# Will this change to a Trainium2 kernel pass its check?

The kernel runs 3 model parts in a row (tinyllama, hgrn, minicpm2) on the 8 cores of one Trainium2 chip. It is written with Tile and Bass and kept as a source tree under src/, which a build step joins into one file. The check builds it, runs it in the instruction-level simulator with the race detector on, and compares the outputs with a reference. The source before the change passes.

## The change

~~~diff
--- a/src/common/arena.py
+++ b/src/common/arena.py
@@ -3,6 +3,7 @@
 F32, BF16 = mybir.dt.float32, mybir.dt.bfloat16
 EPS = 1e-6
 RA, RB, RC, RD = (24576 * i for i in range(4))
+RAT, RBT, RDT = RA + 23040, RB + 23040, RD + 15360
 RXS, RX = 4, 6144
 RX0 = 4 * 24576
 TXR = RX0 + RXS * RX
@@ -12,28 +13,31 @@
 W0 = Y0 + 12288
 E0 = W0 + 16896
 C0 = E0 + 8448
-BYTES = C0 + 12928
+Z0 = C0 + 12928
+BYTES = Z0 + 1280
+HT, WT = H0 + 12288, W0 + 13824
 TABLE = {
     "rx": (RX0, [128, RXS, 3072], BF16),
     "txr": (TXR, [128, 4608], BF16),
     "t_qkv": (RA, [128, 16, 384], BF16),
-    "t_kv": (RD, [128, 2, 16, 64], BF16),
     "t_o": (RA + 12288, [128, 16, 256], BF16),
     "t_gate": (RB, [128, 16, 704], BF16),
     "t_up": (RC, [128, 16, 704], BF16),
+    "t_kv": (RD, [128, 2, 16, 64], BF16),
     "t_down": (RD, [128, 6, 2048], BF16),
-    "h_yuf": (RB, [128, 3, 12, 192], BF16),
-    "h_o": (RB + 13824, [96, 2, 1536], BF16),
-    "h_gate": (RC, [128, 12, 512], BF16),
-    "h_up": (RC + 12288, [128, 12, 512], BF16),
-    "h_down": (RD, [128, 4, 1536], BF16),
-    "m_kraw": (RA, [128, 5, 24, 64], BF16),
-    "m_qkv": (RA + 15360, [128, 12, 320], BF16),
-    "m_up": (RA, [128, 12, 480], BF16),
-    "m_v": (RB, [128, 5, 24, 64], BF16),
-    "m_o": (RB + 15360, [64, 3, 1536], BF16),
-    "m_gate": (RD + 12288, [128, 12, 480], BF16),
-    "m_down": (RC, [128, 4, 1536], BF16),
+    "h_yuf": (RA, [128, 3, 12, 192], BF16),
+    "h_o": (RA + 13824, [96, 2, 1536], BF16),
+    "h_gate": (H0, [128, 12, 512], BF16),
+    "h_up": (Y0, [128, 12, 512], BF16),
+    "h_down": (X0, [128, 4, 1536], BF16),
+    "m_kraw": (RB, [128, 24, 5, 64], BF16),
+    "m_qkv": (RB + 15360, [128, 12, 320], BF16),
+    "kT": (RC, [128, 12, 640], BF16),
+    "m_o": (RC + 15360, [64, 3, 1536], BF16),
+    "m_v": (RD, [128, 24, 5, 64], BF16),
+    "m_gate": (RA, [128, 12, 480], BF16),
+    "m_up": (RA + 11520, [128, 12, 480], BF16),
+    "m_down": (RB, [128, 4, 1536], BF16),
     "xt": (X0, [128, 3, 2048], BF16),
     "hT": (H0, [128, 16, 384], BF16),
     "junk": (Y0, [128, 2048], BF16),
@@ -52,7 +56,7 @@
     "tu": (W0 + 12288, [128, 2, 192], F32),
     "x1": (W0 + 13824, [128, 2, 384], F32),
     "rxa": (W0 + 3072, [128, 2304], BF16),
-    "hx": (Y0, [128, 2, 12, 192], BF16),
+    "hx": (RDT, [128, 2, 12, 192], BF16),
     "zf": (W0, [96, 2, 192], F32),
     "tf": (W0 + 1536, [96, 2, 192], F32),
     "keep": (W0 + 3072, [96, 2, 192], F32),
@@ -60,7 +64,7 @@
     "trail": (W0 + 6144, [96, 2, 2, 192], F32),
     "zy": (W0 + 9216, [96, 2, 192], F32),
     "ty": (W0 + 10752, [96, 2, 192], F32),
-    "ts": (Y0 + 9216, [96, 2, 2, 192], BF16),
+    "ts": (RAT, [96, 2, 2, 192], BF16),
     "raw2": (E0, [128, 2, 3, 96], BF16),
     "own2": (E0 + 1152, [128, 2, 3, 96], F32),
     "own2g": (E0 + 3456, [128, 2, 3, 96], F32),
@@ -93,36 +97,35 @@
     "rb": (C0 + 9824, [128, 2, 192], F32),
     "sq": (C0 + 11360, [128, 384], BF16),
     "diag": (C0 + 12128, [96, 2, 96], F32),
-    "xr": (X0, [128, 8, 72], F32),
-    "x3": (X0 + 2304, [128, 288], BF16),
-    "h3": (X0 + 2880, [128, 288], BF16),
-    "x4": (X0 + 3456, [128, 288], F32),
-    "qkv3": (X0 + 4608, [24, 5, 64], F32),
-    "new3": (X0 + 5888, [24, 5, 64], BF16),
-    "rope3": (X0 + 6528, [24, 4, 128], F32),
-    "qblk": (X0 + 8576, [128, 940], BF16),
-    "p3": (X0 + 10464, [72, 641], BF16),
-    "tg3": (Y0, [128, 96], F32),
-    "th3": (Y0 + 384, [128, 96], F32),
-    "tw3": (Y0 + 768, [128, 96], F32),
-    "tu3": (Y0 + 1152, [128, 96], F32),
-    "hid3": (Y0 + 1536, [128, 4, 24], BF16),
-    "tx3": (Y0 + 1728, [128, 2, 288], BF16),
-    "pT3": (Y0 + 2880, [128, 5, 72], BF16),
-    "pick": (Y0 + 3616, [24, 72], BF16),
-    "vexp": (Y0 + 3776, [72, 128], BF16),
-    "diag3": (Y0 + 4032, [72, 72], BF16),
-    "mixT": (Y0 + 4192, [64, 3, 24], BF16),
-    "knew": (Y0 + 4352, [128, 12], BF16),
-    "trig3": (Y0 + 4384, [24, 2, 32], BF16),
-    "top3": (Y0 + 4512, [72, 3], F32),
-    "r3": (Y0 + 4544, [24, 4], F32),
-    "diag24": (Y0 + 4576, [24, 24], F32),
-    "rb24": (Y0 + 4672, [128, 2, 24], F32),
-    "sq3": (Y0 + 4864, [128, 288], BF16),
-    "y2": (Y0 + 5440, [128, 288], BF16),
-    "rows2": (Y0 + 6016, [24, 1536], BF16),
-    "kT": (H0, [128, 12, 640], BF16),
+    "xr": (RDT, [128, 8, 72], F32),
+    "x3": (RDT + 2304, [128, 288], BF16),
+    "h3": (RDT + 2880, [128, 288], BF16),
+    "x4": (RDT + 3456, [128, 288], F32),
+    "qkv3": (RDT + 4608, [24, 5, 64], F32),
+    "rows2": (RDT + 4608, [24, 1536], BF16),
+    "new3": (RDT + 5888, [24, 5, 64], BF16),
+    "rope3": (RDT + 6560, [24, 4, 128], F32),
+    "qblk": (WT, [128, 940], BF16),
+    "pT3": (WT + 1888, [128, 5, 72], BF16),
+    "mixT": (WT + 2624, [64, 3, 24], BF16),
+    "pick": (WT + 2784, [24, 72], BF16),
+    "p3": (HT, [72, 641], BF16),
+    "tg3": (HT + 1312, [128, 96], F32),
+    "th3": (HT + 1696, [128, 96], F32),
+    "tw3": (HT + 2080, [128, 96], F32),
+    "tu3": (HT + 2464, [128, 96], F32),
+    "hid3": (HT + 2848, [128, 4, 24], BF16),
+    "tx3": (RBT, [128, 2, 288], BF16),
+    "vexp": (RBT + 1152, [72, 128], BF16),
+    "sq3": (Z0, [128, 288], BF16),
+    "y2": (Z0, [128, 288], BF16),
+    "diag3": (Z0 + 576, [72, 72], BF16),
+    "knew": (Z0 + 736, [128, 12], BF16),
+    "trig3": (Z0 + 768, [24, 2, 32], BF16),
+    "top3": (Z0 + 896, [72, 3], F32),
+    "r3": (Z0 + 928, [24, 4], F32),
+    "diag24": (Z0 + 960, [24, 24], F32),
+    "rb24": (Z0 + 1056, [128, 2, 24], F32),
 }
 def open_all(nc, base, psum):
     m = SimpleNamespace(ps=psum)
--- a/src/common/consts.py
+++ b/src/common/consts.py
@@ -32,15 +32,17 @@
     pool.wait_ge(k.s.vz, 3)
     for h in range(2):
         pool.tensor_tensor(out=m.parity[:, h : h + 1], in0=m.diag[0:8, h, 0:1], in1=m.diag[0:8, h, 1:2], op=ALU.add).then_inc(cst, 1)
-def vectors(k, nd):
+def first(k):
     nc, m, s = k.nc, k.m, k.s
-    nc.scalar.dma_start(out=m.g0[:], in_=k.ins["tinyllama_g_a"][:].rearrange("(p k) -> p k", p=128)).then_inc(s.vin, 16)
+    nc.scalar.dma_start(out=m.g0[:], in_=k.ins["tinyllama_g_a"][:].rearrange("(p k) -> p k", p=128)).then_inc(s.g0, 16)
     nc.scalar.wait_ge(s.vz, 1)
     for key, (row, rows) in VEC.items():
         v = k.ins[key]
         nc.scalar.dma_start(out=m.vraw[row : row + rows, 0 : v.shape[0] // rows], in_=v[:].rearrange("(r n) -> r n", r=rows)).then_inc(s.vin, 16)
-    nc.tensor.wait_ge(s.cst, READY)
-    nc.tensor.wait_ge(s.vin, 16 * (len(VEC) + 1))
+def vectors(k, nd):
+    nc, m, s = k.nc, k.m, k.s
+    nc.tensor.wait_ge(s.vin, 16 * len(VEC))
+    nc.tensor.wait_ge(s.eD, nd - 2)
     pt = bank(m, nd % 3, BF16)[:, 0:64]
     nc.tensor.transpose(pt, m.vraw[:], m.ident[0:64, 0:64]).then_inc(s.fD, 1)
     nc.vector.wait_ge(s.fD, nd + 1)
--- a/src/common/ffn.py
+++ b/src/common/ffn.py
@@ -11,11 +11,13 @@
     nc, m, s = k.nc, k.m, k.s
     tok = rb[0].shape[1]
     def step(q):
-        (*weights, n), (j, i) = pairs[q // 2], divmod(q, 2)
+        (*weights, n, loaded), (j, i) = pairs[q // 2], divmod(q, 2)
         u, w = u0 + j, (u0 + j) % 2
         def fill(t):
             for wait in ready if q == 0 else ():
                 nc.tensor.wait_ge(*wait)
+            if i == 0 and loaded:
+                nc.tensor.wait_ge(*loaded)
             nc.tensor.wait_ge(s.eD, t - 2)
             for b in range(nb):
                 op = nc.tensor.matmul(bank(m, t % 3)[0:n, 0:tok], weights[i](b), x(b), start=b == 0, stop=b == nb - 1)
--- a/src/common/sems.py
+++ b/src/common/sems.py
@@ -1,9 +1,9 @@
 from types import SimpleNamespace
 from src.common.arena import RXS
-LDS = 16
+LDS = 18
 NAMES = (
     *("fD", "eD", "fA", "eA"),
-    *("cst", "vz", "vin", "cred"),
+    *("cst", "vz", "vin", "g0", "cred"),
     *("trig", "own", "kv", "sq", "ms", "rstd", "rope", "mx", "rcp", "nm", "pv", "mixed"),
     *("pay", "sqd", "powd", "dgd", "th", "tw", "hid"),
     *("hx", "tf", "rec", "ts", "ownd"),
--- a/src/common/stream.py
+++ b/src/common/stream.py
@@ -1,4 +1,4 @@
-DMAS = (4, 4, 4, 4, 4, 5, 4, 4, 4, 4, 4, 4, 5, 4, 4, 4)
+DMAS = (4, 4, 4, 4, 4, 4, 4, 4, 4, 4, 4, 4, 4, 4, 4, 4, 4, 4)
 def fetch(k, n, parts, *after):
     sp = k.nc.sync
     assert len(parts) == DMAS[n]
--- a/src/hgrn/feed.py
+++ b/src/hgrn/feed.py
@@ -3,9 +3,9 @@
 def hidden(k, c, u, piece, rb):
     m, s = k.m, k.s
     rx = exchange.view(k, piece, 288)
-    pairs = [(*[lambda b, t=t, j=j: t[:, b, 128 * j : 128 * j + 128] for t in (m.h_gate, m.h_up)], 128) for j in range(STEPS)]
+    pairs = [(*[lambda b, t=t, j=j: t[:, b, 128 * j : 128 * j + 128] for t in (m.h_gate, m.h_up)], 128, None) for j in range(STEPS)]
     hid = lambda j: m.hid[:, j, 192 * c : 192 * c + 192]
-    ready = [exchange.arrived(k, piece), stream.loaded(k, 9)]
+    ready = [exchange.arrived(k, piece), stream.loaded(k, 8), stream.loaded(k, 9)]
     return ffn.hidden(k, u, pairs, lambda b: block(rx, b), NB, (m.rb[:, c], lambda: (s.eA, rb())), hid, ready)
 def down(k, c, nd, na, u, sent, turns=TURNS):
     m, s = k.m, k.s
@@ -18,7 +18,7 @@
     rx = exchange.view(k, piece, 288)
     x = lambda b: rx[:, 2 * (b // 3) + 1, 96 * (b % 3) + 72 : 96 * (b % 3) + 96]
     gate, up = (lambda b, j, t=t: t[:, b, 128 * j : 128 * j + 128] for t in (m.h_gate, m.h_up))
-    nd = ffn.thin(k, nd, 0, NB, x, gate, up, (m.rb[:, 1, 168:192], (s.eA, rb)), [exchange.arrived(k, piece), stream.loaded(k, 9)])
+    nd = ffn.thin(k, nd, 0, NB, x, gate, up, (m.rb[:, 1, 168:192], (s.eA, rb)), [exchange.arrived(k, piece), stream.loaded(k, 8), stream.loaded(k, 9)])
     weights = lambda i, b: m.h_down[:, i, 128 * b : 128 * b + 128]
     return ffn.thin_sums(k, nd, STEPS, lambda i: m.hid3[:, i, :], weights, m.tx3[:, 0], [(s.tn, 3), stream.loaded(k, 10)])
 
--- a/src/hgrn/gates.py
+++ b/src/hgrn/gates.py
@@ -23,7 +23,7 @@
     def fill(q, w):
         def write(t):
             if q == 0:
-                nc.tensor.wait_ge(*stream.loaded(k, 7))
+                nc.tensor.wait_ge(*stream.loaded(k, 6))
             nc.tensor.wait_ge(s.eD, t - 2)
             for i in range(2):
                 for b in range(NB):
--- a/src/hgrn/mix.py
+++ b/src/hgrn/mix.py
@@ -4,6 +4,6 @@
     m, s = k.m, k.s
     weights = lambda i, b: m.h_o[:, i, 128 * b : 128 * b + 128]
     parts = m.txr[:, 2304 * c : 2304 * c + 2304]
-    ready = [(s.ts, c + 1), stream.loaded(k, 8)]
+    ready = [(s.ts, c + 1), stream.loaded(k, 7)]
     return ffn.down(k, nd, na, TURNS, 2, lambda i: m.ts[:, c, i, :], weights, lambda p: unit_place(parts, p), ready, sent)
 
--- a/src/hgrn/plan.py
+++ b/src/hgrn/plan.py
@@ -5,17 +5,18 @@
     m, ins = k.m, k.ins
     w = [blocks(ins[f"hgrn_w_{x}"], 0, 12) for x in "yuf"]
     parts = [(m.h_yuf[:, 2], w[2]), (m.h_yuf[:, 1], w[1]), *halves(m.h_yuf[:, 0], ins["hgrn_w_y"], 12)]
-    stream.fetch(k, 7, parts, *after)
+    stream.fetch(k, 6, parts, *after)
 def o(k):
     w = k.ins["hgrn_w_o"]
-    stream.fetch(k, 8, [(k.m.h_o[:, i, 768 * h : 768 * h + 768], w[96 * i : 96 * i + 96, 768 * h : 768 * h + 768]) for i in range(2) for h in range(2)])
-def gate_up(k):
-    stream.fetch(k, 9, halves(k.m.h_gate, k.ins["hgrn_w_mgate"], 12) + halves(k.m.h_up, k.ins["hgrn_w_mup"], 12))
+    stream.fetch(k, 7, [(k.m.h_o[:, i, 768 * h : 768 * h + 768], w[96 * i : 96 * i + 96, 768 * h : 768 * h + 768]) for i in range(2) for h in range(2)])
+def gate_up(k, *after):
+    stream.fetch(k, 8, stream.quarters(k.m.h_gate, k.ins["hgrn_w_mgate"], 12), *after)
+    stream.fetch(k, 9, stream.quarters(k.m.h_up, k.ins["hgrn_w_mup"], 12))
 def down(k, *after):
     stream.fetch(k, 10, stream.quarters(k.m.h_down, k.ins["hgrn_w_mdown"], 4), *after)
 def own(k, c, rx, arrived):
-    sp = k.nc.sync
-    sp.wait_ge(*arrived)
-    src = rx.rearrange("p s (j t) -> p (s j) t", j=2)[:, bass.ds((k.pid // 2) * 3, 3), bass.ds((k.pid % 2) * 96, 96)]
-    sp.dma_start(out=k.m.raw2[:, c], in_=src).then_inc(k.s.raw[c], 16)
+    q, pid = k.nc.scalar, k.pid_act
+    q.wait_ge(*arrived)
+    src = rx.rearrange("p s (j t) -> p (s j) t", j=2)[:, bass.ds((pid // 2) * 3, 3), bass.ds((pid % 2) * 96, 96)]
+    q.dma_start(out=k.m.raw2[:, c], in_=src).then_inc(k.s.raw[c], 16)
 
--- a/src/main.py
+++ b/src/main.py
@@ -10,7 +10,7 @@
     return {**t_config.SHARDS, **h_config.SHARDS, **m_config.SHARDS}
 def tile_stack_tinyllama_hgrn_minicpm2_kernel(tc, ins, outs):
     nc = tc.nc
-    k = SimpleNamespace(nc=nc, tc=tc, ins=ins, pid=nc.sync.partition_id(), s=sems.open_all(tc))
+    k = SimpleNamespace(nc=nc, tc=tc, ins=ins, pid=nc.sync.partition_id(), pid_act=nc.scalar.partition_id(), s=sems.open_all(tc))
     y0d = [nc.dram_tensor(f"y0d{c}", [8, 96, 512], BF16) for c in range(2)]
     y1d = [nc.dram_tensor(f"y1d{c}", [8, 96, 384], BF16) for c in range(2)]
     base = (nc.sbuf_base + 31) // 32 * 32
--- a/src/minicpm2/attend.py
+++ b/src/minicpm2/attend.py
@@ -46,13 +46,14 @@
     nc.tensor.wait_ge(s.m3, 5)
     nc.tensor.wait_ge(s.eD, nd)
     nc.tensor.wait_ge(s.eA, expanded)
-    nc.tensor.wait_ge(*stream.loaded(k, 12))
+    nc.tensor.wait_ge(*stream.loaded(k, 13))
     nc.tensor.matmul(ps, m.vexp[:], m.diag3[:], start=True, stop=False, skip_group_check=True)
     for j in range(PAIRS):
         for i in range(BLK):
-            last = j == PAIRS - 1 and i == BLK - 1
-            w = m.m_v[:, i, 2 * j : 2 * j + 2, :].rearrange("p b e -> p (b e)")
-            op = nc.tensor.matmul(ps[:, 6 * j : 6 * j + 6], w, m.pT3[:, i, 6 * j : 6 * j + 6], start=False, stop=last, skip_group_check=True)
+            for half in range(2):
+                at = 6 * j + 3 * half
+                out = ps[64 * half : 64 * half + 64, at : at + 3]
+                op = nc.tensor.matmul(out, m.m_v[:, 2 * j + half, i, :], m.pT3[:, i, at : at + 3], start=False, stop=i == BLK - 1, skip_group_check=True)
     op.then_inc(s.fD, 1)
     view = ps.rearrange("p (j h g) -> p h g j", h=2, g=G)
     nc.vector.wait_ge(s.fD, nd + 1)
--- a/src/minicpm2/feed.py
+++ b/src/minicpm2/feed.py
@@ -6,17 +6,17 @@
 def output(k, nd, mixed):
     m, s = k.m, k.s
     weights = lambda i, b: m.m_o[:, i, 128 * b : 128 * b + 128]
-    return ffn.thin_sums(k, nd, G, lambda i: m.mixT[:, i, :], weights, m.tx3[:, 1], [(s.eD, mixed), stream.loaded(k, 13)])
+    return ffn.thin_sums(k, nd, G, lambda i: m.mixT[:, i, :], weights, m.tx3[:, 1], [(s.eD, mixed), stream.loaded(k, 14)])
 def hidden(k, nd, rb):
     nc, m, s = k.nc, k.m, k.s
     x = lambda b: m.h3[:, 24 * b : 24 * b + 24]
     gate, up = (lambda b, j, t=t: t[:, b, HIDDEN[j] : HIDDEN[j] + 128] for t in (m.m_gate, m.m_up))
-    ready = [(s.m3, 6), stream.loaded(k, 11), stream.loaded(k, 14)]
+    ready = [(s.m3, 6), stream.loaded(k, 15), stream.loaded(k, 16)]
     nd = ffn.thin(k, nd, 1, NB, x, gate, up, (m.rb24[:, 0], (s.eA, rb)), ready)
     nc.vector.wait_ge(s.tn, 6)
     nc.vector.memset(m.hid3[0:32, 3, :], 0.0).then_inc(s.m3, 1)
     weights = lambda i, b: m.m_down[:, i, 128 * b : 128 * b + 128]
-    return ffn.thin_sums(k, nd, 4, lambda i: m.hid3[:, i, :], weights, m.tx3[:, 0], [(s.m3, 8), stream.loaded(k, 15)], (s.sent3, 16))
+    return ffn.thin_sums(k, nd, 4, lambda i: m.hid3[:, i, :], weights, m.tx3[:, 0], [(s.m3, 8), stream.loaded(k, 17)], (s.sent3, 16))
 def close(k, nd):
     nc, m, s = k.nc, k.m, k.s
     v = nc.vector
--- a/src/minicpm2/keys.py
+++ b/src/minicpm2/keys.py
@@ -6,10 +6,11 @@
 def pair(k, j, na):
     nc, m, s = k.nc, k.m, k.s
     pt = bank(m, 3 + na % 3, BF16)[:, 0:640]
-    nc.tensor.wait_ge(*stream.loaded(k, 5))
+    nc.tensor.wait_ge(*stream.loaded(k, 11))
     nc.tensor.wait_ge(s.eA, na - 2)
     for i in range(BLK):
-        op = nc.tensor.transpose(pt[:, 128 * i : 128 * i + 128], m.m_kraw[:, i, 2 * j : 2 * j + 2, :].rearrange("p b e -> p (b e)"), m.ident[:])
+        for half in range(2):
+            op = nc.tensor.transpose(pt[64 * half : 64 * half + 64, 128 * i : 128 * i + 128], m.m_kraw[:, 2 * j + half, i, :], m.ident[:])
     op.then_inc(s.fA, 1)
     nc.scalar.wait_ge(s.fA, na + 1)
     nc.scalar.activation(out=m.kT[:, j, :], in_=pt, func=ACTF.Copy).then_inc(s.eA, 1)
--- a/src/minicpm2/plan.py
+++ b/src/minicpm2/plan.py
@@ -5,25 +5,25 @@
     for i, key in enumerate(("cos", "sin")):
         k.nc.sync.dma_start(out=k.m.trig3[:, i], in_=k.ins[f"minicpm2_{key}"][0:1, :].to_broadcast([24, 32])).then_inc(k.s.trig3, 16)
 def _past(tile, past):
-    rows = past[:, 0, :, :].rearrange("b (p k) e -> p k b e", k=BLK)
-    return [(tile[:, i], rows[:, i]) for i in range(BLK)]
+    rows = past[:, 0, :, :].rearrange("b (p k) e -> p b (k e)", k=BLK)
+    flat = tile[:].rearrange("p b k e -> p b (k e)")
+    return [(flat[:, 6 * i : 6 * i + 6], rows[:, 6 * i : 6 * i + 6]) for i in range(4)]
 def keys(k, *after):
-    stream.fetch(k, 5, _past(k.m.m_kraw, k.ins["minicpm2_k_past"]), *after)
+    stream.fetch(k, 11, _past(k.m.m_kraw, k.ins["minicpm2_k_past"]), *after)
 def qkv(k):
     m, ins = k.m, k.ins
     parts = halves(m.m_qkv[:, :, 0:192], ins["minicpm2_w_q"], 12)
     parts += [(m.m_qkv[:, :, at : at + 64], blocks(ins[f"minicpm2_{key}"], 0, 12)) for at, key in ((192, "w_k"), (256, "w_v"))]
-    stream.fetch(k, 6, parts)
-def gate(k):
-    stream.fetch(k, 11, quarters(k.m.m_gate, k.ins["minicpm2_w_gate"], 12))
+    stream.fetch(k, 12, parts)
 def values(k, *after):
-    stream.fetch(k, 12, _past(k.m.m_v, k.ins["minicpm2_v_past"]), *after)
+    stream.fetch(k, 13, _past(k.m.m_v, k.ins["minicpm2_v_past"]), *after)
 def o(k):
     w = k.ins["minicpm2_w_o"][:, :].rearrange("(g e) n -> e g n", g=3)
-    stream.fetch(k, 13, [(k.m.m_o[:, :, 384 * i : 384 * i + 384], w[:, :, 384 * i : 384 * i + 384]) for i in range(4)])
-def up(k, *after):
-    stream.fetch(k, 14, quarters(k.m.m_up, k.ins["minicpm2_w_up"], 12), *after)
+    stream.fetch(k, 14, [(k.m.m_o[:, :, 384 * i : 384 * i + 384], w[:, :, 384 * i : 384 * i + 384]) for i in range(4)])
+def gate_up(k, *after):
+    stream.fetch(k, 15, quarters(k.m.m_gate, k.ins["minicpm2_w_gate"], 12), *after)
+    stream.fetch(k, 16, quarters(k.m.m_up, k.ins["minicpm2_w_up"], 12))
 def down(k, *after):
     w = k.ins["minicpm2_w_down"]
-    stream.fetch(k, 15, [(k.m.m_down[:, i], w[at : at + 128, :]) for i, at in enumerate(HIDDEN)], *after)
+    stream.fetch(k, 17, [(k.m.m_down[:, i], w[at : at + 128, :]) for i, at in enumerate(HIDDEN)], *after)
 
--- a/src/minicpm2/project.py
+++ b/src/minicpm2/project.py
@@ -7,7 +7,7 @@
     nc, m, s = k.nc, k.m, k.s
     ps = bank(m, nd % 3)[0:24, 0:320]
     nc.tensor.wait_ge(s.m3, 1)
-    nc.tensor.wait_ge(*stream.loaded(k, 6))
+    nc.tensor.wait_ge(*stream.loaded(k, 12))
     nc.tensor.wait_ge(s.eD, nd - 2)
     for b in range(NB):
         op = nc.tensor.matmul(ps, m.h3[:, 24 * b : 24 * b + 24], m.m_qkv[:, b, :], start=b == 0, stop=b == NB - 1)
--- a/src/schedule.py
+++ b/src/schedule.py
@@ -22,10 +22,13 @@
     t_plan.qkv(k)
     t_plan.small(k)
     t_plan.o(k)
-    t_plan.gate_up(k)
-    e0 = consts.vectors(k, 0)
+    t_plan.gate_up(k, 0)
+    t_plan.gate_up(k, 1)
+    consts.first(k)
     embed.pack(k)
+    e0 = 0
     nd, na = embed.run(k, e0), 0
+    nd = consts.vectors(k, nd)
     seen, exped, turned = {}, {}, {}
     def step(u):
         nonlocal nd, na
@@ -48,7 +51,6 @@
             seen[t - 1] = nd
     nd = project.flip(k, 2, nd)
     seen[2] = nd
-    t_plan.down(k, (s.kv, 34), exchange.arrived(k, 1))
     for u in range(15):
         step(u)
         if u == 10:
@@ -90,8 +92,12 @@
         exchange.gather(k, 2 + c, m.txp[:, c], s.sent[c])
         exchange.let_go(k, c)
         sums(c, 192, 2, 1 + c, 0)()
-    m_plan.keys(k, (s.fD, nd))
-    m_plan.qkv(k)
+    t_plan.gate_up(k, 2, exchange.arrived(k, 3))
+    t_plan.down(k, (s.kv, 34))
+    h_plan.gates(k, (s.fD, nd))
+    h_plan.o(k)
+    h_plan.gate_up(k, exchange.arrived(k, 1))
+    h_plan.down(k)
     def key(j):
         def run():
             nonlocal na
@@ -113,15 +119,10 @@
         pool.wait_ge(s.eA, na)
         exchange.scatter(k, 4 + c, m.txr[:, 0:3072].rearrange("p (s f) -> p s f", s=8), s.sentr[0])
         exchange.let_go(k, 2 + c)
-    downed = na
-    for j in range(12):
-        key(j)()
-    turned = na
-    h_plan.gates(k, (s.fD, gated))
-    h_plan.o(k)
-    h_plan.gate_up(k)
-    h_plan.down(k, (s.fA, downed))
-    m_plan.gate(k)
+    m_plan.keys(k, (s.fD, gated))
+    m_plan.qkv(k)
+    m_plan.values(k, (s.fA, na), exchange.arrived(k, 7))
+    m_plan.o(k)
     gates.biases(k)
     for c in range(2):
         gates.gain(k, c, exchange.view(k, 6 + c, 384), exchange.arrived(k, 6 + c))
@@ -136,7 +137,9 @@
         nd = pipeline.run(nd, steps)
         if c == 0:
             sums(1, 192, 2, 4, 16)()
-        merge.prepare(k, c)
+            for j in range(12):
+                key(j)()
+            turned = na
     for c in range(2):
         nd, na = h_mix.run(k, c, nd, na, (s.sentr[0], 32))
         pool.wait_ge(s.eD, nd)
@@ -146,13 +149,13 @@
         exchange.let_go(k, 6 + c)
     nd0, na0 = nd, na
     for c in range(2):
+        merge.prepare(k, c)
         nd = pipeline.run(nd, [merge.mixed(k, c, 8 + c, 48, summed, 2 + c)])
         sums(c, 96, 3, 5 + c, 32)()
     merge.residual(k, nd)
-    m_plan.values(k, (s.fA, na0), (s.eD, nd0))
-    m_plan.o(k)
     m_plan.small(k)
-    m_plan.up(k, (s.eA, turned))
+    m_plan.gate_up(k, (s.fA, na0), (s.eD, nd0), exchange.arrived(k, 11))
+    m_plan.down(k)
     enter.clear(k)
     steps = h_feed.hidden(k, 0, u, 10, rb(0))
     steps[2:2] = [root(0, 48, None, 1536, 4)]
@@ -173,7 +176,6 @@
     flipped, expanded = nd, na
     m_attend.scores(k, [(s.eD, flipped), (s.eA, turned)])
     nd = pipeline.run(nd, steps[4:], 0)
-    m_plan.down(k, (s.fD, nd))
     m_attend.softmax(k)
     nd = m_attend.turn(k, nd)
     nd = m_attend.mix(k, nd, expanded)
--- a/src/tinyllama/embed.py
+++ b/src/tinyllama/embed.py
@@ -1,5 +1,6 @@
 from concourse import mybir
 from src.common.arena import BF16, EPS, bank
+from src.common.consts import READY
 from src.tinyllama.config import D
 ALU, ACTF = mybir.AluOpType, mybir.ActivationFunctionType
 def pack(k):
@@ -9,6 +10,8 @@
         nc.gpsimd.tensor_copy(out=m.t_qkv[:, :, 256 + 64 * i : 320 + 64 * i], in_=m.t_kv[:, i]).then_inc(s.kv, 1)
 def run(k, nd):
     nc, m, s = k.nc, k.m, k.s
+    nc.tensor.wait_ge(s.cst, READY)
+    nc.vector.wait_ge(s.g0, 16)
     for t in range(3):
         nc.scalar.wait_ge(s.xin[t], 16)
         nc.scalar.wait_ge(s.sq, t)
--- a/src/tinyllama/feed.py
+++ b/src/tinyllama/feed.py
@@ -4,9 +4,12 @@
     m, s = k.m, k.s
     rx = exchange.view(k, piece, 384)
     x = lambda b: rx[:, b // 2, 192 * (b % 2) : 192 * (b % 2) + 192]
-    pairs = [(*[lambda b, t=t, at=at, n=n: t[:, b, at : at + n] for t in (m.t_gate, m.t_up)], n) for at, n in HIDDEN]
+    loads = {0: stream.loaded(k, 2), 2: stream.loaded(k, 3), 4: stream.loaded(k, 4)}
+    pairs = []
+    for j, (at, n) in enumerate(HIDDEN):
+        pairs.append((*[lambda b, t=t, at=at, n=n: t[:, b, at : at + n] for t in (m.t_gate, m.t_up)], n, loads.get(j)))
     hid = lambda j: m.hid[0 : HIDDEN[j][1], j, 192 * c : 192 * c + 192]
-    ready = [exchange.arrived(k, piece), stream.loaded(k, 2), stream.loaded(k, 3)]
+    ready = [exchange.arrived(k, piece)]
     return ffn.hidden(k, u, pairs, x, NB, (m.rb[:, c], lambda: (s.eA, rb())), hid, ready)
 def down(k, c, nd, na, u, sent):
     m, s = k.m, k.s
@@ -14,5 +17,5 @@
     weights = lambda i, b: m.t_down[0 : HIDDEN[i][1], i, 128 * b : 128 * b + 128]
     place = lambda pair: m.txr[:, 192 * pair[0] : 192 * pair[0] + 384].rearrange("p (j t) -> p j t", j=2)
     turns = [(2 * q, 2 * q + 1) for q in range(8)]
-    return ffn.down(k, nd, na, turns, len(HIDDEN), hid, weights, place, [(s.hid, u), stream.loaded(k, 4)], (s.sentr[0], sent))
+    return ffn.down(k, nd, na, turns, len(HIDDEN), hid, weights, place, [(s.hid, u), stream.loaded(k, 5)], (s.sentr[0], sent))
 
--- a/src/tinyllama/plan.py
+++ b/src/tinyllama/plan.py
@@ -18,12 +18,15 @@
     sp.dma_start(out=m.own[:], in_=own.rearrange("(t p) n -> p t n", p=96)).then_inc(k.s.own, 16)
 def o(k):
     stream.fetch(k, 1, stream.quarters(k.m.t_o, k.ins["tinyllama_w_o"], 16))
-def gate_up(k):
-    stream.fetch(k, 2, stream.quarters(k.m.t_gate, k.ins["tinyllama_w_gate"], 16))
-    stream.fetch(k, 3, stream.quarters(k.m.t_up, k.ins["tinyllama_w_up"], 16))
+def gate_up(k, i, *after):
+    cols = slice(256 * i, min(256 * i + 256, 704))
+    parts = []
+    for t, key in ((k.m.t_gate, "gate"), (k.m.t_up, "up")):
+        parts += stream.halves(t[:, :, cols], k.ins[f"tinyllama_w_{key}"][:, cols], 16)
+    stream.fetch(k, 2 + i, parts, *after)
 def down(k, *after):
     w, t = k.ins["tinyllama_w_down"], k.m.t_down
     parts = [(t[:, 2 * i : 2 * i + 2], blocks(w, 256 * i, 2)) for i in range(2)]
     parts += [(t[0:96, 4 + i], w[512 + 96 * i : 608 + 96 * i, :]) for i in range(2)]
-    stream.fetch(k, 4, parts, *after)
+    stream.fetch(k, 5, parts, *after)
 
~~~

## Review

No result has been printed yet; the diff moves many tiles of the arena, renumbers the weight loads and reorders src/schedule.py. This look asks how src/schedule.py, from line 80 on, orders gathers, loads and compute before the change.

~~~text
$ cat -n src/schedule.py | sed -n '80,159p'
80	            nonlocal na
81	            na = norm.spread(k, c, na, r)
82	            at["rb", c] = na
83	        return run
84	    summed = lambda: at["summed"]
85	    rb = lambda c: lambda: at["rb", c]
86	    at["summed"] = 0
87	    for c in range(2):
88	        nd = t_mix.run(k, c, nd, exchange.view(k, c, 384), exchange.arrived(k, c), 16, summed())
89	        pool.wait_ge(s.pay, 1 + c)
90	        exchange.gather(k, 2 + c, m.txp[:, c], s.sent[c])
91	        exchange.let_go(k, c)
92	        sums(c, 192, 2, 1 + c, 0)()
93	    m_plan.keys(k, (s.fD, nd))
94	    m_plan.qkv(k)
95	    def key(j):
96	        def run():
97	            nonlocal na
98	            na = keys.pair(k, j, na)
99	        return run
100	    u = 0
101	    for c in range(2):
102	        steps = t_feed.hidden(k, c, u, 2 + c, rb(c))
103	        steps[2:2] = [root(c, 16, 8, 2048, c)]
104	        steps[4:4] = [spread(c, c)]
105	        if c:
106	            steps[7:7] = [close.step(k, 0, 4, 32, summed, y0)]
107	            steps[11:11] = [sums(0, 192, 2, 3, 16), rows.step(k, 0, 512, ROWS0, lambda: (s.eD, y0[0]), 0, y0d[0], s.root0)]
108	        nd = pipeline.run(nd, steps)
109	        u += 6
110	        gated = nd
111	        nd, na = t_feed.down(k, c, nd, na, u, 16 * c)
112	        pool.wait_ge(s.eD, nd)
113	        pool.wait_ge(s.eA, na)
114	        exchange.scatter(k, 4 + c, m.txr[:, 0:3072].rearrange("p (s f) -> p s f", s=8), s.sentr[0])
115	        exchange.let_go(k, 2 + c)
116	    downed = na
117	    for j in range(12):
118	        key(j)()
119	    turned = na
120	    h_plan.gates(k, (s.fD, gated))
121	    h_plan.o(k)
122	    h_plan.gate_up(k)
123	    h_plan.down(k, (s.fA, downed))
124	    m_plan.gate(k)
125	    gates.biases(k)
126	    for c in range(2):
127	        gates.gain(k, c, exchange.view(k, 6 + c, 384), exchange.arrived(k, 6 + c))
128	        h_plan.own(k, c, exchange.view(k, 6 + c, 384), exchange.arrived(k, 6 + c))
129	        steps = gates.steps(k, c, rb(c))
130	        steps[1:1] = [root(c, 32, 6, 1536, 2 + c)]
131	        steps[3:3] = [spread(c, 2 + c)]
132	        if c == 0:
133	            steps[4:4] = [close.step(k, 1, 5, 32, summed, y0)]
134	        else:
135	            steps[5:5] = [rows.step(k, 1, 512, ROWS0, lambda: (s.eD, y0[1]), 0, y0d[1], s.root0)]
136	        nd = pipeline.run(nd, steps)
137	        if c == 0:
138	            sums(1, 192, 2, 4, 16)()
139	        merge.prepare(k, c)
140	    for c in range(2):
141	        nd, na = h_mix.run(k, c, nd, na, (s.sentr[0], 32))
142	        pool.wait_ge(s.eD, nd)
143	        pool.wait_ge(s.eA, na)
144	        pool.wait_ge(s.raw[c], 16)
145	        exchange.scatter(k, 8 + c, m.txr[:, 2304 * c : 2304 * c + 2304].rearrange("p (s f) -> p s f", s=8), s.sentr[c])
146	        exchange.let_go(k, 6 + c)
147	    nd0, na0 = nd, na
148	    for c in range(2):
149	        nd = pipeline.run(nd, [merge.mixed(k, c, 8 + c, 48, summed, 2 + c)])
150	        sums(c, 96, 3, 5 + c, 32)()
151	    merge.residual(k, nd)
152	    m_plan.values(k, (s.fA, na0), (s.eD, nd0))
153	    m_plan.o(k)
154	    m_plan.small(k)
155	    m_plan.up(k, (s.eA, turned))
156	    enter.clear(k)
157	    steps = h_feed.hidden(k, 0, u, 10, rb(0))
158	    steps[2:2] = [root(0, 48, None, 1536, 4)]
159	    steps[4:4] = [spread(0, 4)]
~~~

This look asks at which offsets src/common/arena.py places the tiles, and who shares RA to RD, X0, H0, Y0, W0.

~~~text
$ cat -n src/common/arena.py | sed -n '1,75p'
1	from types import SimpleNamespace
2	from concourse import mybir
3	F32, BF16 = mybir.dt.float32, mybir.dt.bfloat16
4	EPS = 1e-6
5	RA, RB, RC, RD = (24576 * i for i in range(4))
6	RXS, RX = 4, 6144
7	RX0 = 4 * 24576
8	TXR = RX0 + RXS * RX
9	X0 = TXR + 9216
10	H0 = X0 + 12288
11	Y0 = H0 + 15360
12	W0 = Y0 + 12288
13	E0 = W0 + 16896
14	C0 = E0 + 8448
15	BYTES = C0 + 12928
16	TABLE = {
17	    "rx": (RX0, [128, RXS, 3072], BF16),
18	    "txr": (TXR, [128, 4608], BF16),
19	    "t_qkv": (RA, [128, 16, 384], BF16),
20	    "t_kv": (RD, [128, 2, 16, 64], BF16),
21	    "t_o": (RA + 12288, [128, 16, 256], BF16),
22	    "t_gate": (RB, [128, 16, 704], BF16),
23	    "t_up": (RC, [128, 16, 704], BF16),
24	    "t_down": (RD, [128, 6, 2048], BF16),
25	    "h_yuf": (RB, [128, 3, 12, 192], BF16),
26	    "h_o": (RB + 13824, [96, 2, 1536], BF16),
27	    "h_gate": (RC, [128, 12, 512], BF16),
28	    "h_up": (RC + 12288, [128, 12, 512], BF16),
29	    "h_down": (RD, [128, 4, 1536], BF16),
30	    "m_kraw": (RA, [128, 5, 24, 64], BF16),
31	    "m_qkv": (RA + 15360, [128, 12, 320], BF16),
32	    "m_up": (RA, [128, 12, 480], BF16),
33	    "m_v": (RB, [128, 5, 24, 64], BF16),
34	    "m_o": (RB + 15360, [64, 3, 1536], BF16),
35	    "m_gate": (RD + 12288, [128, 12, 480], BF16),
36	    "m_down": (RC, [128, 4, 1536], BF16),
37	    "xt": (X0, [128, 3, 2048], BF16),
38	    "hT": (H0, [128, 16, 384], BF16),
39	    "junk": (Y0, [128, 2048], BF16),
40	    "qk": (Y0, [128, 3, 5, 64], F32),
41	    "turned": (Y0 + 3840, [128, 3, 5, 64], BF16),
42	    "v": (Y0 + 5760, [128, 3, 64], BF16),
43	    "qkT": (Y0 + 6144, [128, 3, 384], BF16),
44	    "e": (Y0 + 8448, [128, 3, 384], BF16),
45	    "rope": (W0, [128, 2, 4, 160], F32),
46	    "own": (W0 + 5120, [96, 4, 256], BF16),
47	    "pT": (W0 + 7168, [128, 3, 384], BF16),
48	    "hid": (W0, [128, 6, 384], BF16),
49	    "tg": (W0 + 7680, [128, 2, 192], F32),
50	    "th": (W0 + 9216, [128, 2, 192], F32),
51	    "tw": (W0 + 10752, [128, 2, 192], F32),
52	    "tu": (W0 + 12288, [128, 2, 192], F32),
53	    "x1": (W0 + 13824, [128, 2, 384], F32),
54	    "rxa": (W0 + 3072, [128, 2304], BF16),
55	    "hx": (Y0, [128, 2, 12, 192], BF16),
56	    "zf": (W0, [96, 2, 192], F32),
57	    "tf": (W0 + 1536, [96, 2, 192], F32),
58	    "keep": (W0 + 3072, [96, 2, 192], F32),
59	    "zu": (W0 + 4608, [96, 2, 192], F32),
60	    "trail": (W0 + 6144, [96, 2, 2, 192], F32),
61	    "zy": (W0 + 9216, [96, 2, 192], F32),
62	    "ty": (W0 + 10752, [96, 2, 192], F32),
63	    "ts": (Y0 + 9216, [96, 2, 2, 192], BF16),
64	    "raw2": (E0, [128, 2, 3, 96], BF16),
65	    "own2": (E0 + 1152, [128, 2, 3, 96], F32),
66	    "own2g": (E0 + 3456, [128, 2, 3, 96], F32),
67	    "x2": (E0 + 5760, [128, 2, 3, 96], F32),
68	    "xs": (E0 + 8064, [128, 3, 24], F32),
69	    "ident": (C0, [128, 128], BF16),
70	    "ones": (C0 + 256, [128, 128], BF16),
71	    "causal": (C0 + 512, [128, 128], BF16),
72	    "identf": (C0 + 768, [128, 128], F32),
73	    "onesf": (C0 + 1280, [128, 128], F32),
74	    "half": (C0 + 1792, [128, 1], F32),
75	    "eps": (C0 + 1824, [128, 1], F32),
~~~

Lines 16-68 gave x1 at W0 + 13824, the bytes the change calls WT, and hT at H0. Hazards so far: qblk, pT3, mixT and pick on x1's bytes, hx on t_down, h_gate on hT, h_up on junk. This look asks who uses these tiles over src.

~~~text
$ grep -rnE 'm\.(x1|xt|hT|qblk|pick|pT3|mixT|junk|hx|ts|h_o|rows2|x3|xr|rope3|vexp)\b' src
src/main.py:24:    nc.sync.dma_start(out=outs[2][:, :], in_=k.m.rows2[:])
src/minicpm2/feed.py:9:    return ffn.thin_sums(k, nd, G, lambda i: m.mixT[:, i, :], weights, m.tx3[:, 1], [(s.eD, mixed), stream.loaded(k, 13)])
src/minicpm2/feed.py:35:        v.tensor_copy(out=m.rows2[:, 128 * first : 128 * (first + n)], in_=pt).then_inc(s.eD, 1)
src/minicpm2/project.py:25:    rope.turn(k, m.new3[:, 0:4], m.qkv3[:, 0:4], m.trig3[:, 0], m.trig3[:, 1], m.rope3, s.rope, roped)
src/minicpm2/project.py:41:        place = m.qblk[rows, 3 * half : 3 * half + 78 * PAIRS].rearrange("p (j x) -> p j x", x=78)[:, :, 0:3]
src/minicpm2/project.py:49:        op = nc.tensor.matmul(ps[:, 64 * half : 64 * half + 64], m.pick[:], m.new3[:, 4, :], start=half == 0, stop=half == 1, skip_group_check=True)
src/minicpm2/project.py:52:    nc.scalar.activation(out=m.vexp[:], in_=ps, func=ACTF.Copy).then_inc(s.eA, 1)
src/minicpm2/enter.py:8:    k.nc.gpsimd.memset(k.m.qblk[:], 0.0).then_inc(k.s.p3, 1)
src/minicpm2/enter.py:10:    k.nc.gpsimd.tensor_copy(out=k.m.pick[:].rearrange("p (a g) -> p a g", g=3), in_=one).then_inc(k.s.p3, 1)
src/minicpm2/enter.py:20:        x = m.x3
src/minicpm2/enter.py:21:        own = m.xr[:].rearrange("p (a h) f -> p h a f", h=2)[:, 1]
src/minicpm2/enter.py:26:        v.scalar_tensor_tensor(out=x[:], in0=ps, scalar=DEPTH, in1=m.x3[:], op0=ALU.mult, op1=ALU.add).then_inc(s.eD, 1)
src/minicpm2/attend.py:12:        nc.tensor.matmul(ps[:, 0:512], m.qblk[:, 72 * j : 72 * j + 72], m.kT[:, j, 0:512], start=j == 0, stop=j == PAIRS - 1)
src/minicpm2/attend.py:14:        q = m.qblk[:, 72 * j : 72 * j + 72]
src/minicpm2/attend.py:41:    nc.vector.tensor_copy(out=m.pT3[:], in_=pt).then_inc(s.eD, 1)
src/minicpm2/attend.py:50:    nc.tensor.matmul(ps, m.vexp[:], m.diag3[:], start=True, stop=False, skip_group_check=True)
src/minicpm2/attend.py:55:            op = nc.tensor.matmul(ps[:, 6 * j : 6 * j + 6], w, m.pT3[:, i, 6 * j : 6 * j + 6], start=False, stop=last, skip_group_check=True)
src/minicpm2/attend.py:60:        op = nc.vector.tensor_copy(out=m.mixT[:, :, half::2], in_=view[64 * half : 64 * half + 64, half])
src/tinyllama/mix.py:30:    nc.vector.tensor_copy(out=m.x1[:, :, 192 * c : 192 * c + 192], in_=ps).then_inc(s.eD, 1)
src/tinyllama/close.py:13:        x1 = m.x1[:, :, 192 * c : 192 * c + 192]
src/tinyllama/project.py:15:        op = nc.tensor.matmul(ps[:, 0:384], m.hT[:, b, t * 128 : t * 128 + 128], m.t_qkv[:, b, :], start=b == 0, stop=b == NB - 1)
src/tinyllama/plan.py:6:        k.nc.sync.dma_start(out=k.m.xt[:, t, :], in_=k.ins["tinyllama_x"][t * 128 : t * 128 + 128, :]).then_inc(k.s.xin[t], 16)
src/tinyllama/embed.py:15:        nc.scalar.activation(out=m.junk[:], in_=m.xt[:, t, :], func=ACTF.Square, accum_out=m.ss[:, t : t + 1]).then_inc(s.sq, 1)
src/tinyllama/embed.py:16:        x = m.xt[:, t, :].rearrange("q (p b) -> q b p", b=16)
src/tinyllama/embed.py:28:            out = m.hT[:, 8 * half : 8 * half + 8, t * 128 : t * 128 + 128]
src/hgrn/gates.py:16:        nc.vector.tensor_scalar(out=m.hx[:, c, b, :], in0=x, scalar1=column(k, "hgrn_g_a", b), scalar2=None, op0=ALU.mult).then_inc(s.hx, 1)
src/hgrn/gates.py:32:                    op = nc.tensor.matmul(place(t)[:, i, :], m.h_yuf[:, w, b, 96 * i : 96 * i + 96], m.hx[:, c, b, :], start=b == 0, stop=b == NB - 1, skip_group_check=True)
src/hgrn/gates.py:71:        v.scalar_tensor_tensor(out=m.ts[:, c], in0=m.zy[:], scalar=0.5, in1=m.trail[:, c], op0=ALU.mult, op1=ALU.mult).then_inc(s.ts, 1)
src/hgrn/mix.py:5:    weights = lambda i, b: m.h_o[:, i, 128 * b : 128 * b + 128]
src/hgrn/mix.py:8:    return ffn.down(k, nd, na, TURNS, 2, lambda i: m.ts[:, c, i, :], weights, lambda p: unit_place(parts, p), ready, sent)
src/hgrn/merge.py:52:    nc.gpsimd.remote_dma_broadcast_einops(m.xr[:], xs, s.xr, s.sentx, repeat="R p f -> S p R f")
src/hgrn/plan.py:11:    stream.fetch(k, 8, [(k.m.h_o[:, i, 768 * h : 768 * h + 768], w[96 * i : 96 * i + 96, 768 * h : 768 * h + 768]) for i in range(2) for h in range(2)])
~~~

The grep shows xr written by remote_dma_broadcast_einops at src/hgrn/merge.py 52, and xr would now share RD + 15360 with hx, read at src/hgrn/gates.py 32. This look asks what orders that broadcast, and what merge.prepare does.

~~~text
$ cat -n src/hgrn/merge.py | sed -n '1,75p'
1	from concourse import mybir
2	from src.common import exchange, fold
3	from src.common.consts import column
4	ALU, ACTF = mybir.AluOpType, mybir.ActivationFunctionType
5	def prepare(k, c):
6	    v, m, s = k.nc.vector, k.m, k.s
7	    v.wait_ge(s.raw[c], 16)
8	    for j in range(3):
9	        op = v.tensor_scalar(out=m.own2[:, c, j], in0=m.raw2[:, c, j], scalar1=column(k, "hgrn_b_o", j), scalar2=None, op0=ALU.add)
10	    op.then_inc(s.ownd, 1)
11	    v.wait_ge(s.ownd, 2 * c + 1)
12	    for j in range(3):
13	        op = v.tensor_scalar(out=m.own2g[:, c, j], in0=m.own2[:, c, j], scalar1=column(k, "hgrn_g_m", j), scalar2=None, op0=ALU.mult)
14	    op.then_inc(s.ownd, 1)
15	def mixed(k, c, piece, sent, summed, pay):
16	    nc, m, s = k.nc, k.m, k.s
17	    fill = lambda t: fold.fill(k, t, exchange.view(k, piece, 288), exchange.arrived(k, piece))
18	    def drain(t):
19	        ps = fold.total(m, t, 288).rearrange("p (j t) -> p j t", j=3)
20	        nc.vector.wait_ge(s.fD, t + 1)
21	        nc.vector.wait_ge(s.ownd, 2 * c + 2)
22	        nc.vector.wait_ge(s.sent[c], sent)
23	        for j in range(3):
24	            out = m.txp[:, c, 96 * j : 96 * j + 96]
25	            op = nc.vector.scalar_tensor_tensor(out=out, in0=ps[:, j], scalar=column(k, "hgrn_g_m", j), in1=m.own2g[:, c, j], op0=ALU.mult, op1=ALU.add)
26	        op.then_inc(s.pay, 1)
27	        nc.vector.tensor_tensor(out=m.x2[:, c], in0=ps, in1=m.own2[:, c], op=ALU.add).then_inc(s.eD, 1)
28	        nc.scalar.wait_ge(s.eD, t + 1)
29	        nc.scalar.wait_ge(s.fA, summed())
30	        nc.scalar.activation(out=m.sq[:, 0:288].rearrange("p (j t) -> p j t", j=3), in_=m.x2[:, c], func=ACTF.Square).then_inc(s.sqd, 1)
31	        nc.gpsimd.wait_ge(s.pay, pay + 1)
32	        exchange.gather(k, piece + 2, m.txp[:, c, 0:288], s.sent[c])
33	        exchange.let_go(k, piece)
34	    return fill, drain
35	def closed(k, c, piece, sent, mark):
36	    nc, m, s = k.nc, k.m, k.s
37	    def fill(t):
38	        mark[c] = t + 1
39	        fold.fill(k, t, exchange.view(k, piece, 288), exchange.arrived(k, piece))
40	    def drain(t):
41	        nc.vector.wait_ge(s.fD, t + 1)
42	        nc.vector.wait_ge(s.sent[c], sent)
43	        v = lambda x: x.rearrange("p (j t) -> p j t", j=3)
44	        nc.vector.tensor_tensor(out=v(m.txp[:, c, 0:288]), in0=v(fold.total(m, t, 288)), in1=m.x2[:, c], op=ALU.add).then_inc(s.eD, 1)
45	    return fill, drain
46	def residual(k, nd):
47	    nc, m, s = k.nc, k.m, k.s
48	    nc.scalar.wait_ge(s.eD, nd)
49	    nc.scalar.activation(out=m.xs[:], in_=m.x2[:, 1, :, 72:96], func=ACTF.Copy).then_inc(s.sqd, 1)
50	    nc.gpsimd.wait_ge(s.sqd, 7)
51	    xs = m.xs[:].rearrange("p j t -> p (j t)")
52	    nc.gpsimd.remote_dma_broadcast_einops(m.xr[:], xs, s.xr, s.sentx, repeat="R p f -> S p R f")
~~~

merge.py 17 and 48-52 order xr after fold of piece 9 and s.eD; prepare waits s.raw and bumps s.ownd. The next hazard is the vector constants now transposed after embed. This look asks what fills vec in src/common/consts.py, and which bank and waits it has.

~~~text
$ cat -n src/common/consts.py | sed -n '1,55p'
1	from concourse import mybir
2	from src.common.arena import BF16, EPS, bank
3	ALU = mybir.AluOpType
4	NEG = -1e30
5	READY = 10
6	VEC = {
7	    "tinyllama_g_m": (0, 2),
8	    "hgrn_g_a": (2, 12),
9	    "hgrn_b_u": (14, 2),
10	    "hgrn_b_f": (16, 2),
11	    "hgrn_b_o": (18, 3),
12	    "hgrn_g_m": (21, 3),
13	    "minicpm2_g_a": (24, 12),
14	    "minicpm2_g_m": (36, 12),
15	}
16	def column(k, key, j, rows=128):
17	    at = VEC[key][0] + j
18	    return k.m.vec[0:rows, at : at + 1]
19	def matrices(k):
20	    m, pool, cst = k.m, k.nc.gpsimd, k.s.cst
21	    pool.memset(m.vraw[:], 0.0).then_inc(k.s.vz, 1)
22	    zero = m.rb[:, 0, 0:128]
23	    for out, value in ((m.ones[:], 1.0), (zero, 0.0), (m.onesf[:], 1.0), (m.half[:], -0.5), (m.eps[:], EPS)):
24	        pool.memset(out, value).then_inc(cst, 1)
25	    pool.wait_ge(cst, 5)
26	    for out, in_, op, fill in ((m.ident, m.ones[:], ALU.is_equal, 0.0), (m.causal, zero, ALU.is_ge, NEG), (m.identf, m.onesf[:], ALU.is_equal, 0.0)):
27	        pool.affine_select(out=out[:], in_=in_, pattern=[[-1, 128]], compare_op=op, fill=fill, base=0, channel_multiplier=1).then_inc(cst, 1)
28	    pool.wait_ge(cst, 8)
29	    for h in range(2):
30	        a = m.identf[0:8, h:8:2]
31	        pool.tensor_tensor(out=m.diag[0:8, h, 0:2], in0=a[:, 0:2], in1=a[:, 2:4], op=ALU.add).then_inc(k.s.vz, 1)
32	    pool.wait_ge(k.s.vz, 3)
33	    for h in range(2):
34	        pool.tensor_tensor(out=m.parity[:, h : h + 1], in0=m.diag[0:8, h, 0:1], in1=m.diag[0:8, h, 1:2], op=ALU.add).then_inc(cst, 1)
35	def vectors(k, nd):
36	    nc, m, s = k.nc, k.m, k.s
37	    nc.scalar.dma_start(out=m.g0[:], in_=k.ins["tinyllama_g_a"][:].rearrange("(p k) -> p k", p=128)).then_inc(s.vin, 16)
38	    nc.scalar.wait_ge(s.vz, 1)
39	    for key, (row, rows) in VEC.items():
40	        v = k.ins[key]
41	        nc.scalar.dma_start(out=m.vraw[row : row + rows, 0 : v.shape[0] // rows], in_=v[:].rearrange("(r n) -> r n", r=rows)).then_inc(s.vin, 16)
42	    nc.tensor.wait_ge(s.cst, READY)
43	    nc.tensor.wait_ge(s.vin, 16 * (len(VEC) + 1))
44	    pt = bank(m, nd % 3, BF16)[:, 0:64]
45	    nc.tensor.transpose(pt, m.vraw[:], m.ident[0:64, 0:64]).then_inc(s.fD, 1)
46	    nc.vector.wait_ge(s.fD, nd + 1)
47	    nc.vector.tensor_copy(out=m.vec[:], in_=pt).then_inc(s.eD, 1)
48	    return nd + 1
~~~

consts.py 22-34 shows half, eps and identf set on gpsimd under s.cst 10, while vec is drained on vector at 46-47 and the g0 load sat under s.vin. This look asks which engines read g0, half, eps and ident in embed.run, and after which waits.

~~~text
$ cat -n src/tinyllama/embed.py | sed -n '1,45p'
1	from concourse import mybir
2	from src.common.arena import BF16, EPS, bank
3	from src.tinyllama.config import D
4	ALU, ACTF = mybir.AluOpType, mybir.ActivationFunctionType
5	def pack(k):
6	    nc, m, s = k.nc, k.m, k.s
7	    nc.gpsimd.wait_ge(s.kv, 32)
8	    for i in range(2):
9	        nc.gpsimd.tensor_copy(out=m.t_qkv[:, :, 256 + 64 * i : 320 + 64 * i], in_=m.t_kv[:, i]).then_inc(s.kv, 1)
10	def run(k, nd):
11	    nc, m, s = k.nc, k.m, k.s
12	    for t in range(3):
13	        nc.scalar.wait_ge(s.xin[t], 16)
14	        nc.scalar.wait_ge(s.sq, t)
15	        nc.scalar.activation(out=m.junk[:], in_=m.xt[:, t, :], func=ACTF.Square, accum_out=m.ss[:, t : t + 1]).then_inc(s.sq, 1)
16	        x = m.xt[:, t, :].rearrange("q (p b) -> q b p", b=16)
17	        for half in range(2):
18	            n = nd + 2 * t + half
19	            pt = bank(m, n % 3, BF16).rearrange("p (b t) -> p b t", b=8)
20	            nc.tensor.wait_ge(s.xin[t], 16)
21	            if n >= 3:
22	                nc.tensor.wait_ge(s.eD, n - 2)
23	            for i in range(8):
24	                op = nc.tensor.transpose(pt[:, i, :], x[:, 8 * half + i, :], m.ident[:])
25	            op.then_inc(s.fD, 1)
26	            nc.vector.wait_ge(s.fD, n + 1)
27	            gain = m.g0[:, 8 * half : 8 * half + 8].unsqueeze(2).to_broadcast([128, 8, 128])
28	            out = m.hT[:, 8 * half : 8 * half + 8, t * 128 : t * 128 + 128]
29	            nc.vector.tensor_tensor(out=out, in0=pt, in1=gain, op=ALU.mult).then_inc(s.eD, 1)
30	    nc.vector.wait_ge(s.sq, 3)
31	    nc.vector.tensor_scalar(out=m.ss[:, 0:3], in0=m.ss[:, 0:3], scalar1=1.0 / D, scalar2=EPS, op0=ALU.mult, op1=ALU.add).then_inc(s.ms, 1)
32	    nc.gpsimd.wait_ge(s.ms, 1)
33	    nc.gpsimd.tensor_tensor(out=m.rs[:, 0:3], in0=m.ss[:, 0:3], in1=m.half[:].to_broadcast([128, 3]), op=ALU.pow).then_inc(s.rstd, 1)
34	    nc.gpsimd.wait_ge(s.rstd, 1)
35	    nc.gpsimd.tensor_scalar(out=m.rs[:, 3:6], in0=m.rs[:, 0:3], scalar1=0.125, scalar2=None, op0=ALU.mult).then_inc(s.rstd, 1)
36	    return nd + 6
~~~

With the change's e0 = 0, embed.py 18-36 has n from 0 to 5, with a wait for s.eD n - 2 from n = 3 on. half is read on gpsimd, which set it and waited at consts.py 25; ident on tensor and g0 on vector come behind the added waits for s.cst and s.g0. The next hazard is hx on t_down's tail. This look asks which engine writes hx and ts in src/hgrn/gates.py, after which waits.

~~~text
$ cat -n src/hgrn/gates.py | sed -n '1,75p'
1	from concourse import mybir
2	from src.common import stream
3	from src.common.arena import bank
4	from src.common.consts import VEC, column
5	from src.hgrn.config import NB
6	ALU, ACTF = mybir.AluOpType, mybir.ActivationFunctionType
7	def biases(k):
8	    at = VEC["hgrn_b_f"][0]
9	    both = k.m.vec[0:96, at : at + 2]
10	    k.nc.vector.tensor_scalar(out=k.m.bias[:], in0=both, scalar1=0.5, scalar2=0.75, op0=ALU.mult, op1=ALU.add).then_inc(k.s.rec, 1)
11	def gain(k, c, rx, arrived):
12	    nc, m, s = k.nc, k.m, k.s
13	    nc.vector.wait_ge(*arrived)
14	    for b in range(NB):
15	        x = rx[:, b // 2, 192 * (b % 2) : 192 * (b % 2) + 192]
16	        nc.vector.tensor_scalar(out=m.hx[:, c, b, :], in0=x, scalar1=column(k, "hgrn_g_a", b), scalar2=None, op0=ALU.mult).then_inc(s.hx, 1)
17	def steps(k, c, rb):
18	    nc, m, s = k.nc, k.m, k.s
19	    v, r = nc.vector, 1 + 4 * c
20	    rms = m.rb[0:96, c].unsqueeze(1).to_broadcast([96, 2, 192])
21	    place = lambda t: bank(m, t % 3)[0:96, 0:384].rearrange("p (i t) -> p i t", i=2)
22	    first = {}
23	    def fill(q, w):
24	        def write(t):
25	            if q == 0:
26	                nc.tensor.wait_ge(*stream.loaded(k, 7))
27	            nc.tensor.wait_ge(s.eD, t - 2)
28	            for i in range(2):
29	                for b in range(NB):
30	                    if q == 0 and i == 0:
31	                        nc.tensor.wait_ge(s.hx, NB * c + b + 1)
32	                    op = nc.tensor.matmul(place(t)[:, i, :], m.h_yuf[:, w, b, 96 * i : 96 * i + 96], m.hx[:, c, b, :], start=b == 0, stop=b == NB - 1, skip_group_check=True)
33	            op.then_inc(s.fD, 1)
34	        return write
35	    def scale(q, z):
36	        def write(t):
37	            first[q] = t + 1
38	            if q == 0:
39	                v.wait_ge(s.eA, rb())
40	                v.wait_ge(s.ts, c)
41	            v.wait_ge(s.fD, t + 1)
42	            v.tensor_tensor(out=z[:], in0=place(t), in1=rms, op=ALU.mult).then_inc(s.eD, 1)
43	            if q == 0:
44	                nc.scalar.wait_ge(s.eD, t + 1)
45	                for i in range(2):
46	                    op = nc.scalar.activation(out=m.tf[:, i], in_=m.zf[:, i], func=ACTF.Tanh, scale=0.5, bias=m.bias[:, i : i + 1])
47	                op.then_inc(s.tf, 1)
48	            if q == 2:
49	                nc.scalar.wait_ge(s.eD, t + 1)
50	                nc.scalar.activation(out=m.ty[:], in_=m.zy[:], func=ACTF.Tanh, scale=0.5).then_inc(s.tf, 1)
51	                recur()
52	        return write
53	    def recur():
54	        v.wait_ge(s.tf, 2 * c + 1)
55	        v.tensor_scalar(out=m.keep[:], in0=m.tf[:], scalar1=0.5, scalar2=0.5, op0=ALU.mult, op1=ALU.add)
56	        v.tensor_scalar(out=m.zf[:], in0=m.tf[:], scalar1=-0.5, scalar2=0.5, op0=ALU.mult, op1=ALU.add).then_inc(s.rec, 1)
57	        v.wait_ge(s.rec, r + 1)
58	        v.wait_ge(s.eD, first[1])
59	        for i in range(2):
60	            op = v.scalar_tensor_tensor(out=m.zu[:, i], in0=m.zu[:, i], scalar=column(k, "hgrn_b_u", i, 96), in1=m.zf[:, i], op0=ALU.add, op1=ALU.mult)
61	        op.then_inc(s.rec, 1)
62	        v.wait_ge(s.rec, r + 2)
63	        for i in range(2):
64	            start = m.trail[:, 0, i, 191:192] if c else 0.0
65	            op = v.tensor_tensor_scan(out=m.trail[:, c, i], data0=m.keep[:, i], data1=m.zu[:, i], initial=start, op0=ALU.mult, op1=ALU.add)
66	        op.then_inc(s.rec, 1)
67	        v.wait_ge(s.tf, 2 * c + 2)
68	        v.wait_ge(s.eD, first[2])
69	        v.scalar_tensor_tensor(out=m.zy[:], in0=m.ty[:], scalar=1.0, in1=m.zy[:], op0=ALU.add, op1=ALU.mult).then_inc(s.rec, 1)
70	        v.wait_ge(s.rec, r + 4)
71	        v.scalar_tensor_tensor(out=m.ts[:, c], in0=m.zy[:], scalar=0.5, in1=m.trail[:, c], op0=ALU.mult, op1=ALU.mult).then_inc(s.ts, 1)
72	    return [(fill(q, w), scale(q, z)) for q, (w, z) in enumerate(((2, m.zf), (1, m.zu), (0, m.zy)))]
~~~

gates.py 13-16 writes hx on vector after the arrival of piece 6 + c, so for c = 0 an order behind the t_down matmuls could come from piece 6 or from vector's earlier waits; ts keeps s.rec. This look asks which turns ffn.down drains on scalar through s.fA, and which engine drains the last turn.

~~~text
$ cat -n src/common/ffn.py | sed -n '1,78p'
1	from concourse import mybir
2	from src.common.arena import bank
3	ALU, ACTF = mybir.AluOpType, mybir.ActivationFunctionType
4	def _gate(k, u, n, tok, hid):
5	    nc, m, s, w = k.nc, k.m, k.s, u % 2
6	    nc.vector.wait_ge(s.th, u + 1)
7	    nc.vector.scalar_tensor_tensor(out=m.tw[0:n, w, 0:tok], in0=m.th[0:n, w, 0:tok], scalar=1.0, in1=m.tg[0:n, w, 0:tok], op0=ALU.add, op1=ALU.mult).then_inc(s.tw, 1)
8	    nc.vector.wait_ge(s.tw, u + 1)
9	    nc.vector.scalar_tensor_tensor(out=hid, in0=m.tw[0:n, w, 0:tok], scalar=0.5, in1=m.tu[0:n, w, 0:tok], op0=ALU.mult, op1=ALU.mult).then_inc(s.hid, 1)
10	def hidden(k, u0, pairs, x, nb, rb, hid, ready):
11	    nc, m, s = k.nc, k.m, k.s
12	    tok = rb[0].shape[1]
13	    def step(q):
14	        (*weights, n), (j, i) = pairs[q // 2], divmod(q, 2)
15	        u, w = u0 + j, (u0 + j) % 2
16	        def fill(t):
17	            for wait in ready if q == 0 else ():
18	                nc.tensor.wait_ge(*wait)
19	            nc.tensor.wait_ge(s.eD, t - 2)
20	            for b in range(nb):
21	                op = nc.tensor.matmul(bank(m, t % 3)[0:n, 0:tok], weights[i](b), x(b), start=b == 0, stop=b == nb - 1)
22	            op.then_inc(s.fD, 1)
23	        def drain(t):
24	            nc.vector.wait_ge(s.fD, t + 1)
25	            if q == 0:
26	                nc.vector.wait_ge(*rb[1]())
27	            if i and u >= 2:
28	                nc.vector.wait_ge(s.hid, u - 1)
29	            nc.vector.tensor_tensor(out=(m.tg, m.tu)[i][0:n, w, 0:tok], in0=bank(m, t % 3)[0:n, 0:tok], in1=rb[0][0:n], op=ALU.mult).then_inc(s.eD, 1)
30	            if i == 0:
31	                nc.scalar.wait_ge(s.eD, t + 1)
32	                if u >= 2:
33	                    nc.scalar.wait_ge(s.tw, u - 1)
34	                nc.scalar.activation(out=m.th[0:n, w, 0:tok], in_=m.tg[0:n, w, 0:tok], func=ACTF.Tanh, scale=0.5).then_inc(s.th, 1)
35	            elif j:
36	                _gate(k, u - 1, pairs[j - 1][2], tok, hid(j - 1))
37	            if q == 2 * len(pairs) - 1:
38	                nc.vector.wait_ge(s.eD, t + 1)
39	                _gate(k, u, n, tok, hid(j))
40	        return fill, drain
41	    return [step(q) for q in range(2 * len(pairs))]
42	def down(k, nd, na, pairs, steps, hid, weights, out, ready, sent, between=lambda q: None):
43	    nc, m, s = k.nc, k.m, k.s
44	    for w in ready:
45	        nc.tensor.wait_ge(*w)
46	    for q, pair in enumerate(pairs):
47	        on_d = q % 2 == 0
48	        t = (nd if on_d else na) + q // 2
49	        ps = bank(m, t % 3 + (0 if on_d else 3))[:, 0:384].rearrange("p (j t) -> p j t", j=2)
50	        nc.tensor.wait_ge(s.eD if on_d else s.eA, t - 2)
51	        for j, block in enumerate(pair):
52	            for i in range(steps):
53	                op = nc.tensor.matmul(ps[:, j, :], weights(i, block), hid(i), start=i == 0, stop=i == steps - 1, skip_group_check=True)
54	        op.then_inc(s.fD if on_d else s.fA, 1)
55	        between(q)
56	        place = out(pair)
57	        if len(place.shape) == 4:
58	            ps = ps.rearrange("p j (h t) -> p j h t", h=2)
59	        if on_d:
60	            nc.vector.wait_ge(s.fD, t + 1)
61	            if q == 0:
62	                nc.vector.wait_ge(*sent)
63	            nc.vector.tensor_copy(out=place, in_=ps).then_inc(s.eD, 1)
64	        else:
65	            nc.scalar.wait_ge(s.fA, t + 1)
66	            if q == 1:
67	                nc.scalar.wait_ge(*sent)
68	            nc.scalar.activation(out=place, in_=ps, func=ACTF.Copy).then_inc(s.eA, 1)
69	    return nd + (len(pairs) + 1) // 2, na + len(pairs) // 2
70	def thin(k, nd, r, nb, x, gate, up, rb, ready):
71	    nc, m, s = k.nc, k.m, k.s
72	    ps = bank(m, nd % 3)[:, 0:192].rearrange("p (i m t) -> p i m t", i=2, m=4)
73	    nc.tensor.wait_ge(s.eD, nd - 2)
74	    for w in ready:
75	        nc.tensor.wait_ge(*w)
76	    for i, weights in enumerate((gate, up)):
77	        for j in range(4):
78	            for b in range(nb):
~~~

ffn.py 46-68 drains even turns on vector after s.fD and odd turns on scalar after s.fA, so turn 7 of the eight t_down turns ends on s.fA, which vector does not wait for there. This look asks whether piece 6 is gathered before that turn, in src/tinyllama/close.py.

~~~text
$ cat -n src/tinyllama/close.py | sed -n '1,40p'
1	from concourse import mybir
2	from src.common import exchange, fold
3	ALU, ACTF = mybir.AluOpType, mybir.ActivationFunctionType
4	def step(k, c, piece, sent, summed, mark):
5	    nc, m, s = k.nc, k.m, k.s
6	    def fill(t):
7	        mark[c] = t + 1
8	        fold.fill(k, t, exchange.view(k, piece, 384), exchange.arrived(k, piece))
9	    def drain(t):
10	        nc.vector.wait_ge(s.fD, t + 1)
11	        nc.vector.wait_ge(s.sent[c], sent)
12	        v = lambda x: x.rearrange("p (j t) -> p j t", j=2)
13	        x1 = m.x1[:, :, 192 * c : 192 * c + 192]
14	        nc.vector.tensor_tensor(out=v(m.txp[:, c]), in0=v(fold.total(m, t, 384)), in1=x1, op=ALU.add).then_inc(s.eD, 1)
15	        nc.scalar.wait_ge(s.eD, t + 1)
16	        nc.scalar.wait_ge(s.fA, summed())
17	        nc.scalar.activation(out=m.sq[:], in_=m.txp[:, c], func=ACTF.Square).then_inc(s.sqd, 1)
18	        nc.gpsimd.wait_ge(s.eD, t + 1)
19	        exchange.gather(k, piece + 2, m.txp[:, c], s.sent[c])
20	        exchange.let_go(k, piece)
21	    return fill, drain
~~~

close.py 18-19 issues the gather of piece 6 at steps[7:7] of the second t_feed.hidden, before the second t_feed.down, so piece 6 does not carry its last turn. This look asks which columns and rows of t_down the last turn of src/tinyllama/feed.py reads.

~~~text
$ cat -n src/tinyllama/feed.py | sed -n '1,20p'
1	from src.common import exchange, ffn, stream
2	from src.tinyllama.config import HIDDEN, NB
3	def hidden(k, c, u, piece, rb):
4	    m, s = k.m, k.s
5	    rx = exchange.view(k, piece, 384)
6	    x = lambda b: rx[:, b // 2, 192 * (b % 2) : 192 * (b % 2) + 192]
7	    pairs = [(*[lambda b, t=t, at=at, n=n: t[:, b, at : at + n] for t in (m.t_gate, m.t_up)], n) for at, n in HIDDEN]
8	    hid = lambda j: m.hid[0 : HIDDEN[j][1], j, 192 * c : 192 * c + 192]
9	    ready = [exchange.arrived(k, piece), stream.loaded(k, 2), stream.loaded(k, 3)]
10	    return ffn.hidden(k, u, pairs, x, NB, (m.rb[:, c], lambda: (s.eA, rb())), hid, ready)
11	def down(k, c, nd, na, u, sent):
12	    m, s = k.m, k.s
13	    hid = lambda i: m.hid[0 : HIDDEN[i][1], i, 192 * c : 192 * c + 192]
14	    weights = lambda i, b: m.t_down[0 : HIDDEN[i][1], i, 128 * b : 128 * b + 128]
15	    place = lambda pair: m.txr[:, 192 * pair[0] : 192 * pair[0] + 384].rearrange("p (j t) -> p j t", j=2)
16	    turns = [(2 * q, 2 * q + 1) for q in range(8)]
17	    return ffn.down(k, nd, na, turns, len(HIDDEN), hid, weights, place, [(s.hid, u), stream.loaded(k, 4)], (s.sentr[0], sent))
~~~

feed.py 13-17 shows turn 7 reading output blocks 14 and 15 of all HIDDEN rows, with row block 3 at bytes RD + 15872 to 16384. This look asks where in src vector waits for s.fA or s.eA, which could order hx behind turn 7, and what HIDDEN holds.

~~~text
$ grep -rnE '(v|vector)\.wait_ge\(.*(eA|fA|rb|arrived|sentr|ready|after)|^HIDDEN' src
src/minicpm2/config.py:6:HIDDEN = (0, 128, 256, 352)
src/common/ffn.py:26:                nc.vector.wait_ge(*rb[1]())
src/common/ffn.py:83:    nc.vector.wait_ge(*rb[1])
src/tinyllama/config.py:6:HIDDEN = ((0, 128), (128, 128), (256, 128), (384, 128), (512, 96), (608, 96))
src/tinyllama/project.py:26:    nc.vector.wait_ge(s.eA, na + 1)
src/tinyllama/attend.py:14:    nc.vector.wait_ge(s.fA, na + 1)
src/tinyllama/attend.py:24:    nc.vector.wait_ge(s.eA, exped)
src/hgrn/gates.py:13:    nc.vector.wait_ge(*arrived)
src/hgrn/gates.py:39:                v.wait_ge(s.eA, rb())
~~~

The grep answers that gates.py 39, after the hx writes, is the s.eA wait on vector in that stretch, and HIDDEN has six row blocks, so no line read orders hx behind turn 7. What does the check report?

## Verdict

1. The change moves hx from Y0 to RD + 15360, inside t_down (RD to RD + 24576). At Y0 it shared no byte with t_down.
2. The readers: tinyllama/feed.py 13-17 gives eight turns; turn 7 reads blocks 14 and 15. Row block 3 spans RD + 12288 to 16384, so columns 1792 to 2047 are RD + 15872 to 16384. hx[:, 0, 1] and hx[:, 0, 2] cover RD + 15744 to 16512: overlap.
3. The writer: gates.py 13-16 writes hx on vector after arrived(6). close.py 18-19 gathers piece 6 from steps[7:7] (schedule.py 106), before the second t_feed.down at 111. Piece 6 therefore proves nothing about that down.
4. Vector's last wait there is s.fD of turn 6 (ffn.py 60). Turn 7 signals s.fA, awaited by scalar (ffn.py 65); the gpsimd waits at schedule.py 112-113 bind gpsimd. Vector's s.eA wait at gates.py 39 follows the hx writes. Nothing orders them.
5. Closed: embed and vec (s.cst, s.g0, s.eD), xr after piece 9 (merge.py 17, 48-52).
6. Open: x1 against qblk was not followed to the end. Step 4 weighs most: data race.

Forecast: data race.

## The check

~~~text
tile_stack_tinyllama_hgrn_minicpm2.py: 35 modules, 1505 lines
E   concourse.bass_interp.WorkerRaceCondition: Worker process crashed during simulation: 1 (exit code 1), 2 (exit code 1), 3 (exit code 1)
E   Worker 1 raised bass_rust.RaceCondition: Single-core race (core 0)
E   WRITE(timed_kernel/hx_137) without proper synchronization with prior op READ(timed_kernel/t_down_105) which is PE instruction #847, but this WRITE is only synchronized with PE instructions through #843.
E   Prior Instruction I-1792 :  PE Matmult out=[dt.float32@banks_set+2560:[[4096, 128], [1, 192]]] in=[dt.bfloat16@timed_kernel/hid_130_set+1344:[[2304, 128], [1, 192]], dt.bfloat16@timed_kernel/t_down_105_set+7936:[[12288, 128], [1, 128]]] start_tensor_calc=False stop_tensor_calc=False tile_size=(128, 128) tile_position=(0, 0)  layer=timed_kernel
E   Current Instruction I-1830 : DVE TensorScalarPtr out=[dt.bfloat16@timed_kernel/hx_137_set+192:[[4608, 128], [1, 192]]] in=[dt.bfloat16@timed_kernel/rx_98_set+6336:[[12288, 128], [1, 192]], dt.float32@timed_kernel/vec_160_set+3:[[64, 128], [1, 1]]] op0=AluOpType.mult reverse0=False op1=AluOpType.bypass reverse1=False apply_transpose=False is_tensor_scalar_addr=False is_scalar_tensor_tensor=False is_tensor_tensor_scan=False negate_second_output=False  update:S[hx]++1 layer=timed_kernel
E   Prior READ AP: PhysicalAccessPattern(ap=[[12288, 128], [1, 128]], offset=7936, dtype=dt.bfloat16, dynamic_ap_info=None, memref='timed_kernel/t_down_105', memsetref='timed_kernel/t_down_105_set', shape_register=None, bass_ap=None)
E   Current WRITE AP: PhysicalAccessPattern(ap=[[4608, 128], [1, 192]], offset=192, dtype=dt.bfloat16, dynamic_ap_info=None, memref='timed_kernel/hx_137', memsetref='timed_kernel/hx_137_set', shape_register=None, bass_ap=None)
E   Shadow view of prior READ:932
E   Shadow view of current WRITE:1019
E   Prior Instruction Traceback:
E     File "test_sim_stack_tinyllama_hgrn_minicpm2.py", line 1161, in test_tile_stack_tinyllama_hgrn_minicpm2
E       _rtest()
E     File "test_sim_stack_tinyllama_hgrn_minicpm2.py", line 867, in test_tile_stack_tinyllama_hgrn_minicpm2
E       _ret = tile_stack_tinyllama_hgrn_minicpm2_kernel(tc, ins, outs)
E     File "src/main.py:20, in tile_stack_tinyllama_hgrn_minicpm2_kernel
E       schedule__layers(k, [x[:, :, :] for x in y0d], [x[:, :, :] for x in y1d])
E     File "src/schedule.py:117, in schedule__layers
E       nd, na = tinyllama_feed__down(k, c, nd, na, u, 16 * c)
E     File "src/tinyllama/feed.py:20, in tinyllama_feed__down
E       return common_ffn__down(k, nd, na, turns, len(tinyllama_config__HIDDEN), hid, weights, place, [(s.hid, u), common_stream__loaded(k, 5)], (s.sentr[0], sent))
E     File "src/common/ffn.py:55, in common_ffn__down
E       op = nc.tensor.matmul(ps[:, j, :], weights(i, block), hid(i), start=i == 0, stop=i == steps - 1, skip_group_check=True)
E   Current Instruction Traceback:
E     File "test_sim_stack_tinyllama_hgrn_minicpm2.py", line 1161, in test_tile_stack_tinyllama_hgrn_minicpm2
E       _rtest()
E     File "test_sim_stack_tinyllama_hgrn_minicpm2.py", line 867, in test_tile_stack_tinyllama_hgrn_minicpm2
E       _ret = tile_stack_tinyllama_hgrn_minicpm2_kernel(tc, ins, outs)
E     File "src/main.py:20, in tile_stack_tinyllama_hgrn_minicpm2_kernel
E       schedule__layers(k, [x[:, :, :] for x in y0d], [x[:, :, :] for x in y1d])
E     File "src/schedule.py:128, in schedule__layers
E       hgrn_gates__gain(k, c, common_exchange__view(k, 6 + c, 384), common_exchange__arrived(k, 6 + c))
E     File "src/hgrn/gates.py:16, in hgrn_gates__gain
E       nc.vector.tensor_scalar(out=m.hx[:, c, b, :], in0=x, scalar1=common_consts__column(k, "hgrn_g_a", b), scalar2=None, op0=hgrn_gates__ALU.mult).then_inc(s.hx, 1)
E   caused by RuntimeError: in instruction I-1830: OpDebugInfo(OpDebugInfoData { op_name: None, tensorizer_id: None, filename: Some("tile_stack_tinyllama_hgrn_minicpm2.py"), lineno: Some(505), bass_funcname: Some("hgrn_gates__gain"), kernel_name: Some("test_tile_stack_tinyllama_hgrn_minicpm2:timed_kernel"), 
E   (The other workers' errors are in this exception's `raised`, and on stderr.)
1 failed
~~~

## Finding the cause

The check answers with the forecast race: hx at element 192, written at gates.py 16, against the PE read of t_down at element 7936 from ffn.py 55 (line 53 before the change). The patch adds the vector wait for turn 7. Does any other unordered access remain once vector waits for s.fA?

The message names a DVE write of hx (element 192, which is c 0, b 1) unordered with PE matmul 847 reading t_down at element 7936 = 3 * 2048 + 1792, so row block 3, output block 14, in turn 7 of the second t_feed.down. Vector is known to follow PE only through 843. ffn.down gives turn 6 to vector through s.fD and turn 7 to scalar through s.fA, and gates.gain waits on vector for piece 6, which close.py 19 gathers before that down. The arena line that moved hx from Y0 to RDT (RD + 15360), inside t_down, set it off: t_down element 7936 lies at RD + 15872, and hx element 192 begins at RD + 15744 and runs 384 bytes, to RD + 16128.

~~~diff
--- a/src/schedule.py
+++ b/src/schedule.py
@@ -123,6 +123,7 @@
     m_plan.qkv(k)
     m_plan.values(k, (s.fA, na), exchange.arrived(k, 7))
     m_plan.o(k)
+    k.nc.vector.wait_ge(s.fA, na)
     gates.biases(k)
     for c in range(2):
         gates.gain(k, c, exchange.view(k, 6 + c, 384), exchange.arrived(k, 6 + c))
~~~

Likely passes: vector then waits for s.fA at the count after the second down, so the hx writes follow every matmul of turn 7. The open point is the pair of sync waits for pieces 1 and 7, which later arrivals could accompany; a complaint there is less likely.

~~~text
tile_stack_tinyllama_hgrn_minicpm2.py: 35 modules, 1506 lines
Relative error of output 0 in the simulator: 4.099e-03
Relative error of output 1 in the simulator: 5.728e-03
Relative error of output 2 in the simulator: 5.610e-03
1 passed
~~~

## Why

In src/common/arena.py the change moved hx from Y0 to RD + 15360, inside t_down. The second t_feed.down reads t_down in eight turns; src/common/ffn.py drains even turns on vector after s.fD and odd turns on scalar after s.fA. On vector, gates.gain then wrote hx after waiting for piece 6, which close.py gathers before that down, so nothing ordered the write behind turn 7. The check reported a RaceCondition: the hx write was synchronized with PE only through 843, while matmul 847 read t_down. Adding a vector wait for s.fA at na before gates.biases, with hx left in place, made the check pass.

In these runs, hx written behind piece 6 and turn 6 failed on t_down's bytes; it held on bytes apart, and on t_down's once vector also awaited turn 7's s.fA.

Read before the verdict: src/schedule.py:80-159, src/common/arena.py:1-75, src/hgrn/merge.py:1-75, src/common/consts.py:1-55, src/tinyllama/embed.py:1-45, src/hgrn/gates.py:1-75, src/common/ffn.py:1-78, src/tinyllama/close.py:1-40, src/tinyllama/feed.py:1-20.
